# Will this change to a Trainium2 kernel pass its check?

The kernel runs 3 model parts in a row (unet, rnnt, qwen05) on the 8 cores of one Trainium2 chip. It is written with Tile and Bass and kept as a source tree under src/, which a build step joins into one file. The check builds it, runs it in the instruction-level simulator with the race detector on, and compares the outputs with a reference. The source before the change passes.

## The change

~~~diff
--- a/src/common/columns.py
+++ b/src/common/columns.py
@@ -1,7 +1,4 @@
 from src.common.arena import BF16
-def load_rows(k, rows, sources):
-    for i, src in enumerate(sources):
-        k.nc.sync.dma_start(out=rows[i : i + 1, 0 : src.shape[-1]], in_=src)
 def to_columns(k, s, cols, rows, bank):
     n, width = rows.shape
     view = k.arena.banks(bank).bitcast(BF16)[0:width, 0:n]
--- a/src/common/kernel.py
+++ b/src/common/kernel.py
@@ -2,12 +2,14 @@
 from src.common import consts
 from src.common import exchange
 from src.common import order
+from src.common import stream
 class Kernel:
     def __init__(self, tc, ins, outs):
         self.tc, self.nc, self.ins, self.outs = tc, tc.nc, ins, outs
         self.arena = arena.Arena(tc)
         self.lines = order.Lines(tc)
         self.c = consts.Consts(self, 0)
+        self.stream, self.pid = stream.Stream(self), self.nc.sync.partition_id()
         self.x = exchange.Exchange(self)
     def group(self, prefix):
         return {n.removeprefix(prefix): x for n, x in self.ins.items() if n.startswith(prefix)}
--- /dev/null
+++ b/src/common/stream.py
@@ -0,0 +1,30 @@
+from typing import NamedTuple
+RING = 12
+class Load(NamedTuple):
+    tensor: object
+    out: object
+    source: object
+def whole(tensor, source):
+    return Load(tensor, tensor[:], source)
+class Stream:
+    def __init__(self, k):
+        self.tc, self.queue = k.tc, k.nc.sync
+        self.ring = [k.tc.alloc_semaphore(f"load{i}") for i in range(RING)]
+        self.gate, self.opened, self.turn = k.tc.alloc_semaphore("gate"), 0, 0
+    def open(self, inst):
+        inst.then_inc(self.gate, 1)
+        self.opened += 1
+    def send(self, loads):
+        done, counts = {}, {}
+        with self.tc.tile_critical(done=done):
+            if self.opened:
+                self.queue.wait_ge(self.gate, self.opened)
+            for load in loads:
+                sem = self.ring[self.turn % RING]
+                self.turn += 1
+                if counts.get(sem):
+                    self.queue.wait_ge(sem, counts[sem])
+                self.queue.dma_start(out=load.out, in_=load.source).then_inc(sem, 16)
+                counts[sem] = counts.get(sem, 0) + 16
+                done.setdefault((sem, counts[sem]), []).append(load.tensor[:])
+
--- a/src/qwen05/ffn.py
+++ b/src/qwen05/ffn.py
@@ -11,6 +11,8 @@
             for b, wt in enumerate((w.gate, w.up)):
                 for t in range(cf.KT):
                     mm = nc.tensor.matmul(ps[0:n, b, :], lhsT=wt[:, t, lo : lo + n], rhs=p.ht[:, t, :], start=t == 0, stop=t == cf.KT - 1)
+                    if m == b == t == 0:
+                        k.stream.open(mm)
                 s.pe.up(mm)
         for m, (lo, n) in enumerate(cf.HT):
             ps, sg = pairs[m % 4], p.sg[m % 2]
@@ -41,10 +43,6 @@
             s.pe.up(mm)
             s.dve.wait(s.pe, b + 1)
             s.dve.up(nc.vector.tensor_add(p.x[:, cols], ps[0:64, b, 0 : cf.HALF], p.x[:, cols]))
-def run(k, p, w):
-    up(k, p, w)
-    down(k, p, w)
-    fold(k, p)
 def finish(k, p):
     k.nc.vector.tensor_copy(p.h[:], p.x[:])
     k.x.gather(p.slots[:], p.h[:], "R t c -> S t R c")
--- /dev/null
+++ b/src/qwen05/layer.py
@@ -0,0 +1,15 @@
+from src.qwen05 import attention as att
+from src.qwen05 import ffn
+from src.qwen05 import norm
+def attention(k, p, w, i):
+    norm.run(k, p, 2 * i)
+    att.run(k, p, w, i)
+def up(k, p, w, i):
+    norm.run(k, p, 2 * i + 1)
+    ffn.up(k, p, w)
+def down(k, p, w):
+    ffn.down(k, p, w)
+    ffn.fold(k, p)
+def finish(k, p):
+    ffn.finish(k, p)
+
--- a/src/qwen05/load.py
+++ b/src/qwen05/load.py
@@ -1,28 +1,30 @@
 from concourse import bass
-def weights(k, w, i):
-    s, ins = k.nc.sync, k.group("qwen05_")
-    pid = s.partition_id() % 7
-    tiles = "(k p) c -> p k c"
+from src.common.stream import Load, whole
+TILES = "(k p) c -> p k c"
+def heads(k):
+    return k.pid % 7
+def attention(k, w, i):
+    ins, loads = k.group("qwen05_"), []
     for j in range(2):
-        s.dma_start(out=w.q[:, :, j * 64 : j * 64 + 64], in_=ins["w_q"][i].rearrange(tiles, p=128)[:, :, bass.ds(pid * 64 + 448 * j, 64)])
-    s.dma_start(out=w.k[:], in_=ins["w_k"][i].rearrange(tiles, p=128))
-    s.dma_start(out=w.v[:], in_=ins["w_v"][i].rearrange(tiles, p=128))
+        loads.append(Load(w.q, w.q[:, :, j * 64 : j * 64 + 64], ins["w_q"][i].rearrange(TILES, p=128)[:, :, bass.ds(heads(k) * 64 + 448 * j, 64)]))
+    loads += [whole(w.k, ins["w_k"][i].rearrange(TILES, p=128)), whole(w.v, ins["w_v"][i].rearrange(TILES, p=128))]
     for j in range(2):
-        s.dma_start(out=w.o[64 * j : 64 * j + 64, :, :], in_=ins["w_o"][i, 448 * j : 448 * j + 448, :].rearrange("(r d) c -> d r c", d=64))
-    for t, n in ((w.gate, "w_gate"), (w.up, "w_up")):
-        s.dma_start(out=t[:], in_=ins[n][i].rearrange(tiles, p=128))
-    s.dma_start(out=w.down[:, 0:4, :], in_=ins["w_down"][i, 0:512, :].rearrange("(m p) c -> p m c", p=128))
-    s.dma_start(out=w.down[0:96, 4, :], in_=ins["w_down"][i, 512:608, :])
+        loads.append(Load(w.o, w.o[64 * j : 64 * j + 64, :, :], ins["w_o"][i, 448 * j : 448 * j + 448, :].rearrange("(r d) c -> d r c", d=64)))
+    return loads
+def mlp(k, w, i):
+    ins = k.group("qwen05_")
+    loads = [whole(t, ins[n][i].rearrange(TILES, p=128)) for t, n in ((w.gate, "w_gate"), (w.up, "w_up"))]
+    loads.append(Load(w.down, w.down[:, 0:4, :], ins["w_down"][i, 0:512, :].rearrange("(m p) c -> p m c", p=128)))
+    loads.append(Load(w.down, w.down[0:96, 4, :], ins["w_down"][i, 512:608, :]))
+    return loads
 def vectors(k, p):
-    s, ins = k.nc.sync, k.group("qwen05_")
-    pid = s.partition_id() % 7
+    ins, loads = k.group("qwen05_"), []
     for i in range(2):
         for j in range(2):
-            s.dma_start(out=p.rows[2 * i : 2 * i + 1, j * 64 : j * 64 + 64], in_=ins["b_q"][i : i + 1, bass.ds(pid * 64 + 448 * j, 64)])
-        s.dma_start(out=p.rows[2 * i + 1 : 2 * i + 2, :], in_=ins["b_k"][i : i + 1, :])
-        s.dma_start(out=p.bv[:, i, :], in_=ins["b_v"][i].partition_broadcast(128))
+            loads.append(Load(p.rows, p.rows[2 * i : 2 * i + 1, j * 64 : j * 64 + 64], ins["b_q"][i : i + 1, bass.ds(heads(k) * 64 + 448 * j, 64)]))
+        loads.append(Load(p.rows, p.rows[2 * i + 1 : 2 * i + 2, :], ins["b_k"][i : i + 1, :]))
+        loads.append(Load(p.bv, p.bv[:, i, :], ins["b_v"][i].partition_broadcast(128)))
     for n, (name, i) in enumerate((("g_a", 0), ("g_m", 0), ("g_a", 1), ("g_m", 1))):
-        s.dma_start(out=p.gains[:, n, :], in_=ins[name][i].partition_broadcast(64))
-    for t, n in zip(p.angles, ("cos", "sin")):
-        s.dma_start(out=t[:], in_=ins[n][:, :].rearrange("(i p) c -> p i c", p=128))
+        loads.append(Load(p.gains, p.gains[:, n, :], ins[name][i].partition_broadcast(64)))
+    return loads + [whole(t, ins[n][:, :].rearrange("(i p) c -> p i c", p=128)) for t, n in zip(p.angles, ("cos", "sin"))]
 
--- a/src/qwen05/plan.py
+++ b/src/qwen05/plan.py
@@ -9,10 +9,10 @@
         self.down = put(f"q{i}_wd", [128, 5, cf.C], BF16)
         self.end = put.at
 class Plan:
-    def __init__(self, k, tables, work):
+    def __init__(self, k, tables, work, slots):
         put = Cursor(k.arena, tables)
         self.mask, self.perm = put("q_mask", [128, 128], BF16), put("q_perm", [128, 128], BF16)
-        self.perm16 = put("q_perm16", [128, 16], F32)
+        self.same = put("q_same", [128, 16], F32)
         self.fold = put("q_fold", [128, 4, 64], BF16)
         self.cos, self.sin = put("q_cos", [128, 512], BF16), put("q_sin", [128, 512], BF16)
         self.gains = put("q_gains", [64, 4, cf.C], BF16)
@@ -40,6 +40,6 @@
         self.hid = put("q_hid", [128, 5, 512], BF16)
         self.part = [put(f"q_part{i}", [128, cf.C], BF16) for i in range(4)]
         self.parts = put("q_parts", [128, 4, cf.C], BF16)
-        self.slots = put("q_slots", [64, 8, cf.C], BF16)
         self.end = put.at
+        self.slots = k.arena.place("q_slots", [64, 8, cf.C], BF16, slots)
 
--- a/src/qwen05/tables.py
+++ b/src/qwen05/tables.py
@@ -4,26 +4,35 @@
 from src.common.arena import BF16
 from src.qwen05 import config as cf
 ALU = mybir.AluOpType
-def run(k, p):
-    nc, g = k.nc, k.nc.gpsimd
-    g.memset(p.mask[:], 0.0)
-    g.affine_select(out=p.mask[:], in_=p.mask[:], pattern=[[-1, 128]], compare_op=ALU.is_ge, fill=cf.MASKED, base=0, channel_multiplier=1)
-    for b in range(4):
-        g.tensor_copy(p.perm[:, b * 32 : b * 32 + 32], k.c.ident[:, (b ^ 1) * 32 : (b ^ 1) * 32 + 32])
-    g.memset(p.fold[:], 0.0)
-    same = p.perm16[:]
-    nc.vector.tensor_reduce(out=same, in_=k.c.ident32[:].rearrange("p (r s) -> p s r", s=16), axis=mybir.AxisListType.X, op=ALU.add)
-    for i in range(4):
-        g.tensor_copy(p.fold[:, i, 16 * i : 16 * i + 16], same)
-    with order.section(k, pe=[p.rows, k.c.ident, k.arena.pairs[3]], dve=[p.cols, k.arena.pairs[3]]) as s:
-        columns.to_columns(k, s, p.cols[:], p.rows[:], 7)
-    for i in (0, 2):
-        nc.vector.tensor_scalar_mul(p.cols[:, i : i + 1], p.cols[:, i : i + 1], 0.125)
-    for src, wide, out, signs in ((p.angles[0], p.angles4[0], p.cos, (1, 1)), (p.angles[1], p.angles4[1], p.sin, (-1, 1))):
+def fixed(k, p):
+    g = k.nc.gpsimd
+    with order.section(k, pool=[p.mask, p.perm, p.fold, k.c.ident, k.c.ident32, p.same]) as s:
+        s.pool.up(g.memset(p.mask[:], 0.0))
         for b in range(4):
-            nc.vector.tensor_scalar_mul(wide[:, :, b, :], src[:], float(signs[b % 2]))
-        ps = k.arena.banks(6).bitcast(BF16)
+            s.pool.up(g.tensor_copy(p.perm[:, b * 32 : b * 32 + 32], k.c.ident[:, (b ^ 1) * 32 : (b ^ 1) * 32 + 32]))
+        s.pool.up(g.memset(p.fold[:], 0.0))
+        s.pool.up(g.tensor_copy(p.same[:], k.c.ident32[:, 0:16]))
+        s.pool.own()
+        for r in range(1, 8):
+            s.pool.up(g.tensor_tensor(out=p.same[:], in0=p.same[:], in1=k.c.ident32[:, 16 * r : 16 * r + 16], op=ALU.add))
+            s.pool.own()
+        s.pool.up(g.affine_select(out=p.mask[:], in_=p.mask[:], pattern=[[-1, 128]], compare_op=ALU.is_ge, fill=cf.MASKED, base=0, channel_multiplier=1))
         for i in range(4):
-            nc.tensor.transpose(ps[:, i * 128 : i * 128 + 128], wide[:, i, :, :].rearrange("p b c -> p (b c)"), k.c.ident[:])
-        nc.vector.tensor_copy(out[:], ps[:, 0:512])
+            s.pool.up(g.tensor_copy(p.fold[:, i, 16 * i : 16 * i + 16], p.same[:]))
+def loaded(k, p):
+    nc, v, pairs = k.nc, k.nc.vector, k.arena.pairs
+    dve = [p.cols, *p.angles, *p.angles4, p.cos, p.sin, *pairs[2:]]
+    with order.section(k, pe=[p.rows, k.c.ident, *p.angles4, *pairs[2:]], dve=dve) as s:
+        s.dve.wait(s.dve, columns.to_columns(k, s, p.cols[:], p.rows[:], 7))
+        for i in (0, 2):
+            s.dve.up(v.tensor_scalar_mul(p.cols[:, i : i + 1], p.cols[:, i : i + 1], 0.125))
+        for n, (src, wide, out, signs) in enumerate(((p.angles[0], p.angles4[0], p.cos, (1, 1)), (p.angles[1], p.angles4[1], p.sin, (-1, 1)))):
+            for b in range(4):
+                count = s.dve.up(v.tensor_scalar_mul(wide[:, :, b, :], src[:], float(signs[b % 2])))
+            s.pe.wait(s.dve, count)
+            ps = k.arena.banks(5 + n).bitcast(BF16)
+            for i in range(4):
+                mm = nc.tensor.transpose(ps[:, i * 128 : i * 128 + 128], wide[:, i, :, :].rearrange("p b c -> p (b c)"), k.c.ident[:])
+            s.dve.wait(s.pe, s.pe.up(mm))
+            s.dve.up(v.tensor_copy(out[:], ps[:, 0:512]))
 
--- a/src/rnnt/layer.py
+++ b/src/rnnt/layer.py
@@ -1,12 +1,14 @@
 from src.rnnt import drive
 from src.rnnt import lstm
 from src.rnnt import mlp
-def run(k, p, y, yrows, x):
+def first(k, p, y, yrows):
     drive.first_state(k, p)
     drive.drive(k, p, y, yrows)
     lstm.run(k, p)
+def second(k, p, x):
     mlp.project(k, p)
     mlp.up(k, p)
     mlp.down(k, p, x)
+def store(k, p):
     mlp.store(k, p)
 
--- a/src/rnnt/load.py
+++ b/src/rnnt/load.py
@@ -1,14 +1,18 @@
+from src.common.stream import Load, whole
 from src.rnnt.config import VECTORS
-def run(k, p):
-    s, ins = k.nc.sync, k.group("rnnt_")
-    at = 0
+def matrix(w, source):
+    rows = source[:, :].rearrange("(k p) c -> k p c", p=128)
+    return [Load(w, w[:, t, :], rows[t]) for t in range(w.shape[1])]
+def first(k, p):
+    ins, loads, at = k.group("rnnt_"), [], 0
     for name, n in VECTORS:
-        s.dma_start(out=p.rows[at : at + n, :], in_=ins[name][:].rearrange("(m p) -> m p", p=128))
+        loads.append(Load(p.rows, p.rows[at : at + n, :], ins[name][:].rearrange("(m p) -> m p", p=128)))
         at += n
     for i, n in enumerate(("b_o", "b_mdown")):
-        s.dma_start(out=p.bias[:, i, :], in_=ins[n][:].partition_broadcast(64))
-    for t, n in zip(p.hc, ("h0", "c0")):
-        s.dma_start(out=t[:], in_=ins[n][:, :])
-    for w, n in ((p.w_in, "w_in"), (p.w_back, "w_back"), (p.w_o, "w_o"), (p.w_up, "w_mup"), (p.w_down, "w_mdown")):
-        s.dma_start(out=w[:], in_=ins[n][:, :].rearrange("(k p) c -> p k c", p=128))
+        loads.append(Load(p.bias, p.bias[:, i, :], ins[n][:].partition_broadcast(64)))
+    loads += [whole(t, ins[n][:, :]) for t, n in zip(p.hc, ("h0", "c0"))]
+    return loads + matrix(p.w_in, ins["w_in"])
+def second(k, p):
+    ins = k.group("rnnt_")
+    return [x for w, n in ((p.w_back, "w_back"), (p.w_o, "w_o"), (p.w_up, "w_mup"), (p.w_down, "w_mdown")) for x in matrix(w, ins[n])]
 
--- a/src/rnnt/lstm.py
+++ b/src/rnnt/lstm.py
@@ -4,8 +4,9 @@
 ACTF = mybir.ActivationFunctionType
 def preload(k, p, i):
     for bank, (m0, m1) in zip(cf.BANKS[i % 2], cf.GROUPS):
-        k.nc.tensor.matmul(
+        mm = k.nc.tensor.matmul(
             k.arena.banks(bank)[:, 0 : (m1 - m0) * 16], lhsT=k.c.ident32[:], rhs=p.drive[:, i, m0:m1, :].rearrange("p m s -> p (m s)"), start=True, stop=False)
+    return mm
 def recur(k, p, state, bank, m0, m1):
     ps = k.arena.banks(bank)
     for m in range(m0, m1):
@@ -17,7 +18,7 @@
     act = [p.sig, p.cand, p.out, p.sigo, p.cell, *pairs]
     dve = [p.sig, p.cand, p.out, p.sigo, p.cell, p.fc, p.ig, p.trail]
     with order.section(k, pe=[p.w_back, p.drive, p.state0, p.trail, k.c.ident32, *pairs], act=act, dve=dve) as s:
-        preload(k, p, 0)
+        k.stream.open(preload(k, p, 0))
         for i in range(cf.STEPS):
             banks = cf.BANKS[i % 2]
             state = (lambda t: p.trail[:, t, i * 16 - 16 : i * 16]) if i else (lambda t: p.state0[:, t * 16 : t * 16 + 16])
--- a/src/rnnt/plan.py
+++ b/src/rnnt/plan.py
@@ -2,16 +2,19 @@
 from src.rnnt.config import VECTORS
 COUNT = sum(n for _, n in VECTORS)
 class Plan:
-    def __init__(self, k, weights, work):
+    def __init__(self, k, weights, work, vectors, rows, slots):
         put = Cursor(k.arena, weights)
         self.w_in, self.w_back = put("r_win", [128, 5, 2560], BF16), put("r_wback", [128, 5, 2560], BF16)
         self.w_o = put("r_wo", [128, 5, 640], BF16)
         self.w_up, self.w_down = put("r_wup", [128, 5, 1280], BF16), put("r_wdown", [128, 10, 640], BF16)
         self.weights_end = put.at
-        put = Cursor(k.arena, work)
+        put = Cursor(k.arena, vectors)
         self.rows, self.cols = put("r_rows", [COUNT, 128], BF16), put("r_cols", [128, COUNT], F32)
         self.bias = put("r_bias", [64, 2, 640], BF16)
         self.hc = [put("r_h0", [16, 640], BF16), put("r_c0", [16, 640], BF16)]
+        self.yrows = k.arena.place("r_yrows", [64, 640], BF16, rows)
+        self.vectors_end = put.at
+        put = Cursor(k.arena, work)
         self.state0, self.cell = put("r_state0", [128, 80], BF16), put("r_cell", [128, 80], F32)
         self.drive = put("r_drive", [128, 4, 20, 16], F32)
         self.sig, self.sigo = put("r_sig", [128, 160], F32), put("r_sigo", [128, 80], F32)
@@ -22,7 +25,7 @@
         self.stats, self.mv, self.w = put("r_stats", [64, 2, 6], F32), put("r_mv", [64, 2], F32), put("r_w", [64, 4], F32)
         self.hn, self.h = put("r_hn", [64, 640], BF16), put("r_h", [128, 5, 64], BF16)
         self.hid = put("r_hid", [128, 10, 64], BF16)
-        self.yrows, self.slots = put("r_yrows", [64, 640], BF16), put("r_slots", [64, 8, 640], BF16)
+        self.slots = k.arena.place("r_slots", [64, 8, 640], BF16, slots)
         self.end = put.at
         at, self.col = 0, {}
         for name, n in VECTORS:
--- a/src/schedule.py
+++ b/src/schedule.py
@@ -1,36 +1,47 @@
 from src.common.kernel import Kernel
-from src.qwen05 import attention as qwen_attention
-from src.qwen05 import ffn as qwen_ffn
+from src.qwen05 import layer as qwen_layer
 from src.qwen05 import load as qwen_load
-from src.qwen05 import norm as qwen_norm
 from src.qwen05 import plan as qwen_plan
 from src.qwen05 import tables as qwen_tables
 from src.rnnt import layer as rnnt_layer
 from src.rnnt import load as rnnt_load
 from src.rnnt import plan as rnnt_plan
 from src.unet import layer as unet_layer
+from src.unet import leave as unet_leave
 from src.unet import load as unet_load
 from src.unet import plan as unet_plan
+KB = 1024
+SLOTS = 152 * KB + 512
 def run(tc, ins, outs):
-    k, kb = Kernel(tc, ins, outs), 1024
-    u = unet_plan.Plan(k, 14 * kb, 111 * kb)
-    unet_load.run(k, u)
-    unet_layer.run(k, u)
-    r = rnnt_plan.Plan(k, 29 * kb, 111 * kb)
-    rnnt_load.run(k, r)
-    q = qwen_plan.Plan(k, 2 * kb, 75 * kb)
-    w = qwen_plan.Weights(k, 160 * kb, 0), qwen_plan.Weights(k, 29 * kb, 1)
-    print("ends", [e / kb for e in (k.c.end, u.weights_end, u.end, r.weights_end, r.end, q.tables_end, q.end, w[0].end, w[1].end)])
-    rnnt_layer.run(k, r, u.y, u.yrows, q.x)
-    qwen_load.vectors(k, q)
-    qwen_tables.run(k, q)
-    qwen_load.weights(k, w[0], 0)
-    for i in range(2):
-        if i:
-            qwen_load.weights(k, w[1], 1)
-        qwen_norm.run(k, q, 2 * i)
-        qwen_attention.run(k, q, w[i], i)
-        qwen_norm.run(k, q, 2 * i + 1)
-        qwen_ffn.run(k, q, w[i])
-    qwen_ffn.finish(k, q)
+    k = Kernel(tc, ins, outs)
+    u = unet_plan.Plan(k, 14 * KB, 111 * KB, SLOTS)
+    r = rnnt_plan.Plan(k, 29 * KB, 111 * KB, 147 * KB, 14 * KB, SLOTS)
+    q = qwen_plan.Plan(k, 2 * KB, 75 * KB, 139 * KB)
+    w = qwen_plan.Weights(k, 163 * KB, 0), qwen_plan.Weights(k, 29 * KB, 1)
+    send = k.stream.send
+    print("ends", [e / KB for e in (k.c.end, u.weights_end, u.end, r.weights_end, r.end, r.vectors_end, q.tables_end, q.end, w[0].end, w[1].end)])
+    def during(stage):
+        if stage == "conv1":
+            send(unet_load.second(k, u) + qwen_load.vectors(k, q))
+            qwen_tables.fixed(k, q)
+        elif stage == "conv2":
+            send(rnnt_load.first(k, r))
+            qwen_tables.loaded(k, q)
+        elif stage == "project":
+            send(rnnt_load.second(k, r) + qwen_load.attention(k, w[0], 0))
+    send(unet_load.first(k, u))
+    unet_layer.run(k, u, during)
+    rnnt_layer.first(k, r, u.y, u.yrows)
+    send(qwen_load.mlp(k, w[0], 0))
+    unet_leave.store(k, u)
+    rnnt_layer.second(k, r, q.x)
+    qwen_layer.attention(k, q, w[0], 0)
+    rnnt_layer.store(k, r)
+    qwen_layer.up(k, q, w[0], 0)
+    send(qwen_load.attention(k, w[1], 1) + qwen_load.mlp(k, w[1], 1))
+    qwen_layer.down(k, q, w[0])
+    qwen_layer.attention(k, q, w[1], 1)
+    qwen_layer.up(k, q, w[1], 1)
+    qwen_layer.down(k, q, w[1])
+    qwen_layer.finish(k, q)
 
--- a/src/unet/attention.py
+++ b/src/unet/attention.py
@@ -1,16 +1,21 @@
 from concourse import mybir
 from src.common import attend
+from src.common import columns
 from src.common import order
 from src.unet import config as cf
 ALU, ACTF = mybir.AluOpType, mybir.ActivationFunctionType
 def project(k, p):
     nc, pairs = k.nc, k.arena.pairs
-    pe = [p.wq, p.wk, p.wv, p.every, *pairs[:3]]
-    with order.section(k, pe=pe, act=[pairs[0], p.q, p.bq8], dve=[*pairs[1:3], p.k, p.v, p.qcols, p.bv]) as s:
+    pe = [p.qrows, k.c.ident, p.wq, p.wk, p.wv, p.every, *pairs]
+    with order.section(k, pe=pe, act=[pairs[0], p.q, p.bq8], dve=[*pairs[1:], p.k, p.v, p.qcols, p.bq8, p.bv]) as s:
+        s.dve.wait(s.dve, columns.to_columns(k, s, p.qcols[:], p.qrows[:], 7))
+        s.act.wait(s.dve, s.dve.up(nc.vector.tensor_scalar_mul(p.bq8[:], p.qcols[:, 0:1], 0.125)))
         for w, pair, line in ((p.wq, pairs[0], s.act), (p.wk, pairs[1], s.dve)):
             for t in range(cf.KT):
                 for b in range(2):
                     mm = nc.tensor.matmul(pair[:, b, 0 : cf.HALF], lhsT=w[:, t, :], rhs=p.every[:, t, b * cf.HALF : (b + 1) * cf.HALF], start=t == 0, stop=t == cf.KT - 1)
+                    if pair is pairs[0] and t == b == 0:
+                        k.stream.open(mm)
             line.wait(s.pe, s.pe.up(mm))
         two = "p (b c) -> p b c"
         s.act.up(nc.scalar.activation(out=p.q[:].rearrange(two, b=2), in_=pairs[0][:, :, 0 : cf.HALF], func=ACTF.Identity, scale=0.125, bias=p.bq8[:]))
--- a/src/unet/conv.py
+++ b/src/unet/conv.py
@@ -7,6 +7,9 @@
                 lo, hi = b * cf.HALF, b * cf.HALF + cf.HALF
                 lo, hi = (max(lo, 1), hi) if j == 0 else (lo, min(hi, cf.T - 1)) if j == 2 else (lo, hi)
                 out = pair[0:80, b, lo - b * cf.HALF : hi - b * cf.HALF]
-                mm = k.nc.tensor.matmul(out, lhsT=w[:, j, t, :], rhs=h[:, t, lo + j - 1 : hi + j - 1], start=n == 0, stop=n == 3 * cf.KT - 1)
+                mm = k.nc.tensor.matmul(
+                    out, lhsT=w[:, j, t, :], rhs=h[:, t, lo + j - 1 : hi + j - 1], start=n == 0, stop=n == 3 * cf.KT - 1)
+                if n == b == 0:
+                    k.stream.open(mm)
         s.pe.up(mm)
 
--- a/src/unet/enter.py
+++ b/src/unet/enter.py
@@ -3,8 +3,8 @@
 from src.common.arena import BF16
 def run(k, p):
     nc, v, pairs = k.nc, k.nc.vector, k.arena.pairs
-    pe = [p.xs, p.rows, p.qrows, k.c.ident, pairs[0], pairs[3]]
-    with order.section(k, pe=pe, dve=[pairs[0], pairs[3], p.x, p.cols, p.qcols, p.bq8, p.pend]) as s:
+    pe = [p.xs, p.rows, k.c.ident, pairs[0], pairs[3]]
+    with order.section(k, pe=pe, dve=[pairs[0], pairs[3], p.x, p.cols, p.pend]) as s:
         ps = k.arena.banks(0).bitcast(BF16)
         for n in range(6):
             mm = nc.tensor.transpose(ps[0:80, n * 128 : n * 128 + 128], p.xs[:, n, :], k.c.ident[:])
@@ -12,6 +12,4 @@
         s.dve.up(v.tensor_copy(p.x[:].rearrange("c (p n) -> c n p", n=6), ps[0:80, 0:768].rearrange("c (n p) -> c n p", n=6)))
         s.dve.wait(s.dve, columns.to_columns(k, s, p.cols[:], p.rows[:], 7))
         s.dve.up(v.tensor_add(p.pend[:], p.col["b_c1c"], p.col["time"]))
-        s.dve.wait(s.dve, columns.to_columns(k, s, p.qcols[:], p.qrows[:], 6))
-        s.dve.up(v.tensor_scalar_mul(p.bq8[:], p.qcols[:, 0:1], 0.125))
 
--- a/src/unet/layer.py
+++ b/src/unet/layer.py
@@ -3,16 +3,18 @@
 from src.unet import enter
 from src.unet import leave
 from src.unet import norms
-def run(k, p):
+def run(k, p, during):
     pairs = k.arena.pairs
     enter.run(k, p)
     norms.first(k, p)
     conv.run(k, p.w1, p.every, pairs[0])
+    during("conv1")
     norms.second(k, p, pairs[0])
     conv.run(k, p.w2, p.every, pairs[1])
+    during("conv2")
     norms.third(k, p, pairs[1])
     attention.project(k, p)
+    during("project")
     attention.heads(k, p)
     leave.run(k, p)
-    leave.store(k, p)
 
--- a/src/unet/load.py
+++ b/src/unet/load.py
@@ -1,17 +1,19 @@
 from concourse import bass
-from src.common import columns
+from src.common.stream import Load, whole
 from src.unet import config as cf
-def run(k, p):
-    s, ins = k.nc.sync, k.group("unet_")
-    s.dma_start(out=p.xs[:], in_=ins["x"][:, :].rearrange("(p n) c -> p n c", n=6))
-    columns.load_rows(k, p.rows, [ins[n][0:1, :] if n == "time" else ins[n][:].unsqueeze(0) for n in cf.GAINS])
-    for w, n in ((p.w1, "w_c1"), (p.w2, "w_c2")):
-        s.dma_start(out=w[:], in_=ins[n][:, :, :].rearrange("j (p k) c -> p j k c", k=5))
-    pair = (s.partition_id() % 5) * cf.PAIR
-    s.dma_start(out=p.bv[:], in_=ins["b_v"][bass.ds(pair, cf.PAIR)].partition_broadcast(128))
-    for i, n in enumerate("qk"):
-        s.dma_start(out=p.qrows[i : i + 1, :], in_=ins["b_" + n][bass.ds(pair, cf.PAIR)].unsqueeze(0))
+TILES = "(p k) c -> p k c"
+def first(k, p):
+    ins = k.group("unet_")
+    loads = [whole(p.xs, ins["x"][:, :].rearrange("(p n) c -> p n c", n=6))]
+    for i, n in enumerate(cf.GAINS):
+        loads.append(Load(p.rows, p.rows[i : i + 1, :], ins[n][0:1, :] if n == "time" else ins[n][:].unsqueeze(0)))
+    return loads + [whole(p.w1, ins["w_c1"][:, :, :].rearrange("j (p k) c -> p j k c", k=cf.KT))]
+def second(k, p):
+    ins, pair = k.group("unet_"), (k.pid % 5) * cf.PAIR
+    loads = [whole(p.w2, ins["w_c2"][:, :, :].rearrange("j (p k) c -> p j k c", k=cf.KT))]
+    loads += [Load(p.qrows, p.qrows[i : i + 1, :], ins["b_" + n][bass.ds(pair, cf.PAIR)].unsqueeze(0)) for i, n in enumerate("qk")]
+    loads.append(whole(p.bv, ins["b_v"][bass.ds(pair, cf.PAIR)].partition_broadcast(128)))
     for w, n in ((p.wq, "w_q"), (p.wk, "w_k"), (p.wv, "w_v")):
-        s.dma_start(out=w[:], in_=ins[n][:, :].rearrange("(p k) c -> p k c", k=5)[:, :, bass.ds(pair, cf.PAIR)])
-    s.dma_start(out=p.wo[:], in_=ins["w_o"][:, :].rearrange("(r p) c -> p r c", p=128))
+        loads.append(whole(w, ins[n][:, :].rearrange(TILES, k=cf.KT)[:, :, bass.ds(pair, cf.PAIR)]))
+    return loads + [whole(p.wo, ins["w_o"][:, :].rearrange("(r p) c -> p r c", p=128))]
 
--- a/src/unet/plan.py
+++ b/src/unet/plan.py
@@ -1,7 +1,7 @@
 from src.common.arena import BF16, Cursor, F32
 from src.unet import config as cf
 class Plan:
-    def __init__(self, k, weights, work):
+    def __init__(self, k, weights, work, slots):
         put = Cursor(k.arena, weights)
         self.w1, self.w2 = put("u_w1", [128, 3, 5, 80], BF16), put("u_w2", [128, 3, 5, 80], BF16)
         self.wq, self.wk, self.wv = (put(f"u_w{n}", [128, 5, 128], BF16) for n in "qkv")
@@ -28,8 +28,8 @@
         self.resid = put("u_resid", [128, 5, 96], F32)
         self.y = put("u_y", [128, 5, 96], BF16)
         self.yrows = put("u_yrows", [96, 640], BF16)
-        self.slots = put("u_slots", [96, 8, 640], BF16)
         self.end = put.at
+        self.slots = k.arena.place("u_slots", [96, 8, 640], BF16, slots)
         self.resid_d = k.nc.dram_tensor("u_resid_d", [640, 96], F32)
         self.col = {n: self.cols[:, i : i + 1] for i, n in enumerate(cf.GAINS)}
         self.norm = [self.stats, self.mv, self.w, self.cols]
~~~

## Review

The diff adds src/common/stream.py, where loads wait on a gate counted by open() inside tile_critical(done=done), and it moves slots, yrows and vectors to new offsets. How does order.py under src/common wait and increment?

~~~text
$ grep -rnE . src/common/order.py
1:from contextlib import contextmanager
2:class Line:
3:    def __init__(self, tc, engine, name):
4:        self.engine, self.sem, self.n = engine, tc.alloc_semaphore(name), 0
5:    def up(self, inst):
6:        inst.then_inc(self.sem, 1)
7:        self.n += 1
8:        return self.n
9:    def wait(self, other, n):
10:        if n > 0:
11:            self.engine.wait_ge(other.sem, n)
12:    def own(self):
13:        self.wait(self, self.n)
14:class Lines:
15:    def __init__(self, tc):
16:        nc = tc.nc
17:        self.pe, self.act, self.dve = Line(tc, nc.tensor, "pe"), Line(tc, nc.scalar, "act"), Line(tc, nc.vector, "dve")
18:        self.pool = Line(tc, nc.gpsimd, "pool")
19:        self.early = []
20:    def finished(self, line, n, *tensors):
21:        self.early.append((line, n, tensors))
22:@contextmanager
23:def section(k, **uses):
24:    done, lines = {}, k.lines
25:    lines.early = []
26:    for name in uses:
27:        getattr(lines, name).n = 0
28:    with k.tc.tile_critical(done=done):
29:        yield lines
30:        for line, n, tensors in [(getattr(lines, e), getattr(lines, e).n, t) for e, t in uses.items()] + lines.early:
31:            done.setdefault((line.sem, n), []).extend(t[:] for t in tensors)
~~~

order.py shows that section() resets Line.n to 0 for each engine named in its uses and hands done pairs of (semaphore, count) to tile_critical. The stream in the diff also restarts counts at 0 per send but keeps opened cumulative. Where does the library define tile_critical and alloc_semaphore?

~~~text
$ grep -rnE 'tile_critical|sem_clear|clear_sem|def alloc_semaphore|critical_done|done=' lib/concourse
(library or docs, not printed)
~~~

The grep pointed to lib/concourse/tile_rust.pyi, line 734 for alloc_semaphore and line 849 for tile_critical. What does the stub say there about tile_critical and the values that semaphores keep between bodies?

~~~text
$ cat -n lib/concourse/tile_rust.pyi | sed -n '845,924p'
(library or docs, not printed)
~~~

The stub gave the signature of tile_critical and nothing on the values that semaphores keep, so that question is still open. What do the documentation pages say about tile_critical, done=, and whether a semaphore restarts from 0 in a later body?

~~~text
$ grep -rnE 'done=|tile_critical|critical section' docs
(library or docs, not printed)
~~~

The grep pointed to docs/trainium-docs/programming-models/02-tile.md, lines 118 to 160 and 324. It says values in done= count from the section's entry. Which rules hold there for a semaphore that one section increments and another waits for, as the gate does, and for order between sections?

~~~text
$ cat -n docs/trainium-docs/programming-models/02-tile.md | sed -n '118,168p'
(library or docs, not printed)
~~~

Lines 147 to 161 of 02-tile.md showed that Tile adds the entry count to waits on a listed semaphore, while the gate stands in no done= dict of the diff and counts cumulatively. Which duties on order inside a body do the numbered items add?

~~~text
$ cat -n docs/trainium-docs/programming-models/02-tile.md | sed -n '168,196p'
(library or docs, not printed)
~~~

Item 2 leaves order inside a body to the kernel's own waits and drains. By line 154, tensors that alloc_sbuf_tensor_at put on shared bytes under different names count as aliases, and Tile orders accesses to them except within a body. Hazards opened: u.yrows, stored after rnnt first, under rnnt work at 111 KB; slots at 152.5 KB; early q vectors under r weights; u.qrows and bq8 moved out of enter; the gate blocking the queue. Where do the unet tiles lie and who uses yrows, slots, qrows?

~~~text
$ grep -rnE 'put\(|store|section|gather|yrows|bq8|qrows|resid_d' src/unet
src/unet/layer.py:17:    leave.store(k, p)
src/unet/plan.py:6:        self.w1, self.w2 = put("u_w1", [128, 3, 5, 80], BF16), put("u_w2", [128, 3, 5, 80], BF16)
src/unet/plan.py:7:        self.wq, self.wk, self.wv = (put(f"u_w{n}", [128, 5, 128], BF16) for n in "qkv")
src/unet/plan.py:8:        self.wo = put("u_wo", [128, 5, 640], BF16)
src/unet/plan.py:9:        self.bv = put("u_bv", [128, 128], BF16)
src/unet/plan.py:12:        self.xs = put("u_xs", [128, 6, 80], BF16)
src/unet/plan.py:13:        self.rows = put("u_rows", [len(cf.GAINS), 80], BF16)
src/unet/plan.py:14:        self.qrows = put("u_qrows", [2, 128], BF16)
src/unet/plan.py:15:        self.cols, self.qcols = put("u_cols", [80, 10], F32), put("u_qcols", [128, 2], F32)
src/unet/plan.py:16:        self.bq8, self.pend = put("u_bq8", [128, 1], F32), put("u_pend", [80, 1], F32)
src/unet/plan.py:17:        self.stats, self.mv, self.w = put("u_stats", [80, 2, 6], F32), put("u_mv", [80, 2], F32), put("u_w", [80, 8], F32)
src/unet/plan.py:18:        self.x = put("u_x", [80, 768], F32)
src/unet/plan.py:19:        self.h = put("u_h", [80, 768], BF16)
src/unet/plan.py:20:        self.every = put("u_every", [128, 5, 768], BF16)
src/unet/plan.py:21:        self.res = put("u_res", [80, 8, 96], F32)
src/unet/plan.py:22:        self.q, self.k, self.v = put("u_q", [128, 768], BF16), put("u_k", [128, 768], BF16), put("u_v", [128, 6, 128], BF16)
src/unet/plan.py:23:        self.p = [put(f"u_p{i}", [128, 768], BF16) for i in range(2)]
src/unet/plan.py:24:        self.pt = [put(f"u_pt{i}", [128, 768], BF16) for i in range(2)]
src/unet/plan.py:25:        self.soft = put("u_soft", [128, 12, 4], F32)
src/unet/plan.py:26:        self.mix = [put(f"u_mix{t}", [128, 128], BF16) for t in range(6)]
src/unet/plan.py:27:        self.mixes, self.mixt = put("u_mixes", [96, 8, 128], BF16), put("u_mixt", [128, 5, 96], BF16)
src/unet/plan.py:28:        self.resid = put("u_resid", [128, 5, 96], F32)
src/unet/plan.py:29:        self.y = put("u_y", [128, 5, 96], BF16)
src/unet/plan.py:30:        self.yrows = put("u_yrows", [96, 640], BF16)
src/unet/plan.py:31:        self.slots = put("u_slots", [96, 8, 640], BF16)
src/unet/plan.py:33:        self.resid_d = k.nc.dram_tensor("u_resid_d", [640, 96], F32)
src/unet/leave.py:6:    with order.section(k, pe=pe, dve=[p.mixt, p.resid, p.y, p.yrows, *pairs[:2]]) as s:
src/unet/leave.py:24:        s.dve.up(nc.vector.tensor_copy(p.yrows[:], ps[0:96, 0:640]))
src/unet/leave.py:25:def store(k, p):
src/unet/leave.py:26:    k.x.gather(p.slots[:], p.yrows[:], "R t c -> S t R c")
src/unet/conv.py:4:    with order.section(k, pe=[w, h, pair]) as s:
src/unet/enter.py:6:    pe = [p.xs, p.rows, p.qrows, k.c.ident, pairs[0], pairs[3]]
src/unet/enter.py:7:    with order.section(k, pe=pe, dve=[pairs[0], pairs[3], p.x, p.cols, p.qcols, p.bq8, p.pend]) as s:
src/unet/enter.py:15:        s.dve.wait(s.dve, columns.to_columns(k, s, p.qcols[:], p.qrows[:], 6))
src/unet/enter.py:16:        s.dve.up(v.tensor_scalar_mul(p.bq8[:], p.qcols[:, 0:1], 0.125))
src/unet/attention.py:9:    with order.section(k, pe=pe, act=[pairs[0], p.q, p.bq8], dve=[*pairs[1:3], p.k, p.v, p.qcols, p.bv]) as s:
src/unet/attention.py:16:        s.act.up(nc.scalar.activation(out=p.q[:].rearrange(two, b=2), in_=pairs[0][:, :, 0 : cf.HALF], func=ACTF.Identity, scale=0.125, bias=p.bq8[:]))
src/unet/attention.py:39:    with order.section(k, pe=pe, act=[*pairs[:3], p.soft, *p.p, *p.pt], dve=[*pairs, p.soft, *p.pt]) as s:
src/unet/load.py:13:        s.dma_start(out=p.qrows[i : i + 1, :], in_=ins["b_" + n][bass.ds(pair, cf.PAIR)].unsqueeze(0))
src/unet/norms.py:12:    k.x.gather(p.every[:], p.h[:].rearrange_multi_partition("(p k) t -> p k t", k=cf.KT), PATTERN)
(47 lines in all)
~~~

The unet sizes from 111 KB sum, unaligned, to 36528 bytes, so u.yrows ends near 146.7 KB, below the r vectors at 147 KB; u weights take 15296 bytes from 14 KB, below 29 KB. r.yrows at 14 KB and early vectors need the end of the q tables. Which q tiles lie in tables and which in work from 75 KB, and where do they end?

~~~text
$ cat -n src/qwen05/plan.py | sed -n '1,45p'
1	from src.common.arena import BF16, Cursor, F32
2	from src.qwen05 import config as cf
3	class Weights:
4	    def __init__(self, k, at, i):
5	        put = Cursor(k.arena, at)
6	        self.q, self.k, self.v = (put(f"q{i}_w{n}", [128, 7, 128], BF16) for n in "qkv")
7	        self.o = put(f"q{i}_wo", [128, 7, cf.C], BF16)
8	        self.gate, self.up = put(f"q{i}_wg", [128, 7, cf.HID], BF16), put(f"q{i}_wu", [128, 7, cf.HID], BF16)
9	        self.down = put(f"q{i}_wd", [128, 5, cf.C], BF16)
10	        self.end = put.at
11	class Plan:
12	    def __init__(self, k, tables, work):
13	        put = Cursor(k.arena, tables)
14	        self.mask, self.perm = put("q_mask", [128, 128], BF16), put("q_perm", [128, 128], BF16)
15	        self.perm16 = put("q_perm16", [128, 16], F32)
16	        self.fold = put("q_fold", [128, 4, 64], BF16)
17	        self.cos, self.sin = put("q_cos", [128, 512], BF16), put("q_sin", [128, 512], BF16)
18	        self.gains = put("q_gains", [64, 4, cf.C], BF16)
19	        self.bv = put("q_bv", [128, 2, 128], BF16)
20	        self.rows, self.cols = put("q_rows", [4, 128], BF16), put("q_cols", [128, 4], F32)
21	        self.tables_end = put.at
22	        put = Cursor(k.arena, work)
23	        self.angles = [put(f"q_angle{i}", [128, 4, 32], BF16) for i in range(2)]
24	        self.angles4 = [put(f"q_angle4{i}", [128, 4, 4, 32], BF16) for i in range(2)]
25	        self.x, self.h = put("q_x", [64, cf.C], F32), put("q_h", [64, cf.C], BF16)
26	        self.sq, self.norm = put("q_sq", [64, cf.C], BF16), put("q_norm", [64, 8], F32)
27	        self.hrows, self.ht = put("q_hrows", [128, 4, cf.C], BF16), put("q_ht", [128, 7, 512], BF16)
28	        self.raw = [put(f"q_raw{i}", [128, 512], BF16) for i in range(2)]
29	        self.t1 = [put(f"q_t1{i}", [128, 512], BF16) for i in range(2)]
30	        self.t2 = [put(f"q_t2{i}", [128, 512], BF16) for i in range(2)]
31	        self.qk = [put(f"q_qk{i}", [128, 512], BF16) for i in range(2)]
32	        self.v = put("q_v", [128, 4, 128], BF16)
33	        self.p = [put(f"q_p{i}", [128, 512], BF16) for i in range(2)]
34	        self.pt = [put(f"q_pt{i}", [128, 512], BF16) for i in range(2)]
35	        self.soft = put("q_soft", [128, 8, 4], F32)
36	        self.mix = [put(f"q_mix{t}", [128, 128], BF16) for t in range(4)]
37	        self.mixes = put("q_mixes", [64, 8, 128], BF16)
38	        self.mixt = put("q_mixt", [128, 7, 64], BF16)
39	        self.sg = [put(f"q_sg{i}", [128, 512], F32) for i in range(2)]
40	        self.hid = put("q_hid", [128, 5, 512], BF16)
41	        self.part = [put(f"q_part{i}", [128, cf.C], BF16) for i in range(4)]
42	        self.parts = put("q_parts", [128, 4, cf.C], BF16)
43	        self.slots = put("q_slots", [64, 8, cf.C], BF16)
44	        self.end = put.at
~~~

The unet grep showed the sections of enter, leave and attention by name but did not show the rnnt side. Where do the rnnt work tiles from 111 KB end relative to u.y and u.yrows, which start near 145 KB?

~~~text
$ cat -n src/rnnt/plan.py | sed -n '1,36p'
1	from src.common.arena import BF16, Cursor, F32
2	from src.rnnt.config import VECTORS
3	COUNT = sum(n for _, n in VECTORS)
4	class Plan:
5	    def __init__(self, k, weights, work):
6	        put = Cursor(k.arena, weights)
7	        self.w_in, self.w_back = put("r_win", [128, 5, 2560], BF16), put("r_wback", [128, 5, 2560], BF16)
8	        self.w_o = put("r_wo", [128, 5, 640], BF16)
9	        self.w_up, self.w_down = put("r_wup", [128, 5, 1280], BF16), put("r_wdown", [128, 10, 640], BF16)
10	        self.weights_end = put.at
11	        put = Cursor(k.arena, work)
12	        self.rows, self.cols = put("r_rows", [COUNT, 128], BF16), put("r_cols", [128, COUNT], F32)
13	        self.bias = put("r_bias", [64, 2, 640], BF16)
14	        self.hc = [put("r_h0", [16, 640], BF16), put("r_c0", [16, 640], BF16)]
15	        self.state0, self.cell = put("r_state0", [128, 80], BF16), put("r_cell", [128, 80], F32)
16	        self.drive = put("r_drive", [128, 4, 20, 16], F32)
17	        self.sig, self.sigo = put("r_sig", [128, 160], F32), put("r_sigo", [128, 80], F32)
18	        self.cand, self.out = put("r_cand", [128, 80], F32), put("r_out", [128, 80], F32)
19	        self.fc, self.ig = put("r_fc", [128, 80], F32), put("r_ig", [128, 80], F32)
20	        self.trail = put("r_trail", [128, 5, 64], BF16)
21	        self.xb, self.x1 = put("r_xb", [64, 2, 320], F32), put("r_x1", [64, 2, 320], F32)
22	        self.stats, self.mv, self.w = put("r_stats", [64, 2, 6], F32), put("r_mv", [64, 2], F32), put("r_w", [64, 4], F32)
23	        self.hn, self.h = put("r_hn", [64, 640], BF16), put("r_h", [128, 5, 64], BF16)
24	        self.hid = put("r_hid", [128, 10, 64], BF16)
25	        self.yrows, self.slots = put("r_yrows", [64, 640], BF16), put("r_slots", [64, 8, 640], BF16)
26	        self.end = put.at
27	        at, self.col = 0, {}
28	        for name, n in VECTORS:
29	            self.col[name] = self.cols[:, at : at + n]
30	            at += n
~~~

Unaligned sums: q tables take 11088 bytes from 2 KB, ending near 12.8 KB; q work takes 65056 bytes from 75 KB, ending near 138.5 KB, below slots at 139 KB; rnnt work without vectors, yrows and slots takes 16872 bytes from 111 KB, ending near 127.5 KB. Which semaphores does a gather into the moved slots use?

~~~text
$ cat -n src/common/exchange.py | sed -n '1,70p'
1	GROUPS = [list(range(8))]
2	class Exchange:
3	    def __init__(self, k):
4	        self.k = k
5	    def open(self, outs, sems):
6	        return self.k.tc.collective(replica_groups=GROUPS, shared_outs=outs, sems=sems)
7	    def gather(self, out, in_, pattern):
8	        self.move([(out, in_)], out, repeat=pattern)
9	    def scatter(self, out, in_, pattern):
10	        self.move([(out, in_)], out, rearrange=pattern)
11	    def move(self, moves, out, **pattern):
12	        with self.open([out], len(moves)) as cc:
13	            sizes = [cc.remote_dma_broadcast_einops(dst, src, remote_sem=sem, **pattern) for (dst, src), sem in zip(moves, cc.sems)]
14	            for (dst, _), sem, n in zip(moves, cc.sems, sizes):
15	                cc.wait_inc(sem, n, acquire=[dst])
~~~

exchange.py lines 5 to 15 showed a gather as a Tile collective with its own sems and an acquire on the destination; they did not show a use of the load ring or gate. The project section gains one PE and two DVE increments from the q bias columns. Do its later waits still name right counts and tiles?

~~~text
$ cat -n src/unet/attention.py | sed -n '6,50p'
6	def project(k, p):
7	    nc, pairs = k.nc, k.arena.pairs
8	    pe = [p.wq, p.wk, p.wv, p.every, *pairs[:3]]
9	    with order.section(k, pe=pe, act=[pairs[0], p.q, p.bq8], dve=[*pairs[1:3], p.k, p.v, p.qcols, p.bv]) as s:
10	        for w, pair, line in ((p.wq, pairs[0], s.act), (p.wk, pairs[1], s.dve)):
11	            for t in range(cf.KT):
12	                for b in range(2):
13	                    mm = nc.tensor.matmul(pair[:, b, 0 : cf.HALF], lhsT=w[:, t, :], rhs=p.every[:, t, b * cf.HALF : (b + 1) * cf.HALF], start=t == 0, stop=t == cf.KT - 1)
14	            line.wait(s.pe, s.pe.up(mm))
15	        two = "p (b c) -> p b c"
16	        s.act.up(nc.scalar.activation(out=p.q[:].rearrange(two, b=2), in_=pairs[0][:, :, 0 : cf.HALF], func=ACTF.Identity, scale=0.125, bias=p.bq8[:]))
17	        s.dve.up(nc.vector.tensor_scalar(out=p.k[:].rearrange(two, b=2), in0=pairs[1][:, :, 0 : cf.HALF], scalar1=p.qcols[:, 1:2], scalar2=None, op0=ALU.add))
18	        for b in range(2):
19	            for r in range(3):
20	                for t in range(cf.KT):
21	                    at = (3 * b + r) * 128
22	                    mm = nc.tensor.matmul(pairs[2][:, b, r * 128 : r * 128 + 128], lhsT=p.every[:, t, at : at + 128], rhs=p.wv[:, t, :], start=t == 0, stop=t == cf.KT - 1)
23	            s.dve.wait(s.pe, s.pe.up(mm))
24	            s.dve.up(nc.vector.tensor_tensor(
25	                out=p.v[:, 3 * b : 3 * b + 3, :], in0=pairs[2][:, b, 0 : cf.HALF].rearrange("p (r c) -> p r c", r=3),
26	                in1=p.bv[:].unsqueeze(1).broadcast_to([128, 3, 128]), op=ALU.add))
27	def items(p):
28	    out = []
29	    for n in range(12):
30	        j, t = n % 2, n // 2
31	        rows = slice(j * 64, j * 64 + 64)
32	        out.append(attend.Item(
33	            q=p.q[rows, t * 128 : t * 128 + 128], keys=[p.k[rows, b * cf.HALF : (b + 1) * cf.HALF] for b in range(2)], masked=False,
34	            values=[p.v[:, r, rows] for r in range(6)], out=p.mix[t][:, rows]))
35	    return out
36	def heads(k, p):
37	    pairs = k.arena.pairs
38	    pe = [p.q, p.k, p.v, k.c.ident, *p.p, *p.pt, *pairs]
39	    with order.section(k, pe=pe, act=[*pairs[:3], p.soft, *p.p, *p.pt], dve=[*pairs, p.soft, *p.pt]) as s:
40	        counts = attend.run(k, s, items(p), p.p, p.pt, p.soft, None)
41	        for t in range(6):
42	            s.finished(s.dve, counts[2 * t + 1], p.mix[t])
43	    k.x.move([(p.mixes[16 * t : 16 * t + 16, :, :], p.mix[t][:]) for t in range(6)], p.mixes[:], rearrange="R (S s) d -> S s R d")
~~~

attention.py lines 13 to 26 take each PE count from up() when issued, so their waits rise along with the added column increments, and the diff lists bank 7 through pairs. Open are the issue order on the sync queue around the unlisted gate, the SBUF limit, and the number of rnnt vectors. What number of rnnt vectors do the lines over src show?

~~~text
$ grep -rnE 'manual_schedule|alloc_|no_sync|issue_after|VECTORS =|^    \("|COUNT|\.yrows|yrows|def (place|banks)|pairs =|sync\.dma_start\(.*(out|resid|d\[)|TileContext|assert|to_columns\(' src
src/qwen05/norm.py:14:    nc, pairs = k.nc, k.arena.pairs
src/qwen05/tables.py:19:        columns.to_columns(k, s, p.cols[:], p.rows[:], 7)
src/qwen05/attention.py:8:    nc, banks, pairs = k.nc, k.arena.banks, k.arena.pairs
src/qwen05/attention.py:40:    pairs = k.arena.pairs
src/qwen05/ffn.py:6:    nc, pairs = k.nc, k.arena.pairs
src/qwen05/ffn.py:24:    nc, pairs = k.nc, k.arena.pairs
src/qwen05/ffn.py:53:        k.nc.sync.dma_start(out=rows[n], in_=p.slots[n * 16 : n * 16 + 16, :, :])
src/schedule.py:24:    rnnt_layer.run(k, r, u.y, u.yrows, q.x)
src/common/arena.py:9:        self.slab = self.nc.alloc_sbuf_tensor("arena", [128, SIZE], mybir.dt.uint8)
src/common/arena.py:11:        self.pairs = [self.nc.alloc_psum_tensor(f"banks{i}", [128, 2, BANK], F32) for i in range(4)]
src/common/arena.py:13:    def place(self, name, shape, dtype, at):
src/common/arena.py:17:        assert at % 32 == 0 and at + size <= SIZE, (name, at, size)
src/common/arena.py:19:        return self.nc.alloc_sbuf_tensor_at(name, list(shape), dtype, offset=self.base + at)
src/common/arena.py:20:    def banks(self, n):
src/common/order.py:4:        self.engine, self.sem, self.n = engine, tc.alloc_semaphore(name), 0
src/common/columns.py:4:        k.nc.sync.dma_start(out=rows[i : i + 1, 0 : src.shape[-1]], in_=src)
src/common/columns.py:5:def to_columns(k, s, cols, rows, bank):
src/rnnt/drive.py:8:    nc, pairs = k.nc, k.arena.pairs
src/rnnt/drive.py:10:        columns.to_columns(k, s, p.cols[:], p.rows[:], 7)
src/rnnt/drive.py:18:    nc, v, pairs = k.nc, k.nc.vector, k.arena.pairs
src/rnnt/config.py:12:VECTORS = (("b_in", 20), ("b_mup", 10), ("g_m", 5), ("b_m", 5))
src/rnnt/lstm.py:16:    nc, v, a, pairs = k.nc, k.nc.vector, k.nc.scalar, k.arena.pairs
src/rnnt/layer.py:4:def run(k, p, y, yrows, x):
src/rnnt/layer.py:6:    drive.drive(k, p, y, yrows)
src/rnnt/mlp.py:52:    with order.section(k, pe=[p.w_down, p.hid, pair], dve=[pair, p.xb, p.yrows, x], act=[x, p.yrows]) as s:
src/rnnt/mlp.py:54:        n = s.dve.up(nc.vector.tensor_add(p.yrows[:].rearrange("t (b c) -> t b c", b=2), pair[0 : cf.ROWS, :, 0 : cf.HALF], p.xb[:]))
src/rnnt/mlp.py:56:        s.act.up(nc.scalar.copy(x[:, 640:896], p.yrows[:, 0:256]))
src/rnnt/mlp.py:58:        s.dve.up(nc.vector.tensor_copy(x[:, 0:640], p.yrows[:]))
src/rnnt/mlp.py:60:    k.x.gather(p.slots[:], p.yrows[:], "R t c -> S t R c")
src/rnnt/mlp.py:63:        k.nc.sync.dma_start(out=rows[n], in_=p.slots[n * 16 : n * 16 + 16, :, :])
src/rnnt/plan.py:3:COUNT = sum(n for _, n in VECTORS)
src/rnnt/plan.py:12:        self.rows, self.cols = put("r_rows", [COUNT, 128], BF16), put("r_cols", [128, COUNT], F32)
src/rnnt/plan.py:25:        self.yrows, self.slots = put("r_yrows", [64, 640], BF16), put("r_slots", [64, 8, 640], BF16)
src/unet/layer.py:7:    pairs = k.arena.pairs
src/unet/plan.py:30:        self.yrows = put("u_yrows", [96, 640], BF16)
src/unet/leave.py:4:    nc, banks, pairs = k.nc, k.arena.banks, k.arena.pairs
src/unet/leave.py:6:    with order.section(k, pe=pe, dve=[p.mixt, p.resid, p.y, p.yrows, *pairs[:2]]) as s:
src/unet/leave.py:24:        s.dve.up(nc.vector.tensor_copy(p.yrows[:], ps[0:96, 0:640]))
src/unet/leave.py:26:    k.x.gather(p.slots[:], p.yrows[:], "R t c -> S t R c")
src/unet/leave.py:29:        k.nc.sync.dma_start(out=rows[n], in_=p.slots[n * 16 : n * 16 + 16, :, :])
(49 lines in all)
~~~

The last result showed VECTORS counts 20, 10, 5, 5, so 40 rows; arena.py line 17 asserts placement against SIZE, whose value was not printed. Shown lines, 40 of 49, did not settle the scheduling mode or the SBUF limit, which stay open. How does the check of the changed kernel come out?

## Verdict

1. The change sends loads in sections on a 12-semaphore ring behind a PE gate, moves slots, vectors and r.yrows, and moves the q bias columns from enter to project.
2. Before, ordinary DMAs had waits from Tile. Now done= lists each loaded tile. By 02-tile.md line 157, Tile adds the entry count of a listed semaphore to the body's own wait_ge and orders its increments across sections; within one send, the code waits before it reuses a ring semaphore.
3. Memory: r vectors take 256+160+2560+2560=5536 bytes from 147 KB, ending near 152.4 KB, below slots at 152.5 KB; those take 10240 bytes, ending at 162.5 KB, below w[0] at 163 KB. q tables end near 12.8 KB, below r.yrows at 14 KB. r work ends near 127.5 KB, so u.yrows survives until its later gather. q.angles share bytes with w_back, which is sent after loaded() has used them; the names differ, so line 154 covers these aliases outside the bodies and at their edges.
4. Project: attention.py takes counts from up(), DVE and ACT wait for the columns, and bank 7 and bq8 are listed. In fixed(), own() separates dependent Pool steps.
5. Gate: in traced order each send after the first follows its opening matmul; the weights that such a matmul reads come from earlier sends, and the one in rnnt/lstm.py reads ident32 and drive instead; gathers in exchange.py are collectives. Heaviest risk: the scheduler could hoist a gated send before other sync DMAs; its mode was not seen. This stays open, likely harmless.
6. Also open: w[0] ends near 205.9 KB; SIZE was not printed, likely enough.

Forecast: passes.

## The check

~~~text
tile_stack_unet_rnnt_qwen05.py: 36 modules, 1068 lines
Relative error of output 0 in the simulator: 2.677e-03
Relative error of output 1 in the simulator: 3.638e-03
Relative error of output 2 in the simulator: 4.127e-03
1 passed
~~~

## What the pass rests on

The changed kernel passed: three outputs with relative errors from 2.677e-03 to 4.127e-03; that does not show which wait holds it. The send loop in stream.py lists each load under an exact ring count and, within one send, waits before it reuses a semaphore. With that wait alone taken away, does the check still tell the counts of the two loads apart?

In Stream.send, the wait on counts[sem] lets a ring semaphore take a second load's 16 increments only after the first load is complete. The done= entry for count 16 relies on it, because later code that depends on that load waits for this value. The second send carries 22 loads on 12 semaphores, so ten are reused. Without the wait, two DMAs in flight add to one semaphore, and increments of both can meet a wait for the first 16.

~~~diff
--- a/src/common/stream.py
+++ b/src/common/stream.py
@@ -22,8 +22,6 @@
             for load in loads:
                 sem = self.ring[self.turn % RING]
                 self.turn += 1
-                if counts.get(sem):
-                    self.queue.wait_ge(sem, counts[sem])
                 self.queue.dma_start(out=load.out, in_=load.source).then_inc(sem, 16)
                 counts[sem] = counts.get(sem, 0) + 16
                 done.setdefault((sem, counts[sem]), []).append(load.tensor[:])
~~~

The build should succeed and the run should stop with a SemaphoreRace on one of the load semaphores, likely in the second send, where a wait for the first 16 can be met by increments of two DMAs.

~~~text
tile_stack_unet_rnnt_qwen05.py: 36 modules, 1066 lines
E   concourse.bass_interp.WorkerRaceCondition: Worker process crashed during simulation: 2 (exit code 1), 4 (exit code 1), 6 (exit code 1), 8 (exit code 1)
E   Worker 2 raised bass_rust.SemaphoreRace: PE (I-4554) waits for semaphore $105 load0 >= 32, which can be met by SP (I-364) (incremented it to 32) and also by SP (I-376) (incremented it to 48): on hardware the wait may pass after either.
E   (The other workers' errors are in this exception's `raised`, and on stderr.)
1 failed
~~~

## Why

In src/common/stream.py, Stream.send gives each load 16 increments on one of 12 ring semaphores and lists its tensor under the resulting count. Before one send reuses a ring semaphore, the sync queue waits for the earlier load's count.

With that wait alone removed, the run failed with a SemaphoreRace: PE waited for load0 >= 32, which could be met by SP I-364, incrementing it to 32, and also by SP I-376, incrementing it to 48. The changed kernel with the wait passed. The runs do not isolate the gate, the moved slots and vectors, or the waits in src/qwen05/tables.py.

In these runs, the kernel failed when loads of one send reused a ring semaphore without a wait between them, and passed where its code had no such unordered reuse.

Read before the verdict: lib/concourse/tile_rust.pyi:845-924, docs/trainium-docs/programming-models/02-tile.md:118-168, docs/trainium-docs/programming-models/02-tile.md:168-196, src/qwen05/plan.py:1-45, src/rnnt/plan.py:1-36, src/common/exchange.py:1-70, src/unet/attention.py:6-50.
